# Will this change to a Trainium2 kernel pass its check?

The kernel runs 3 model parts in a row (whispe, codegen350, persimmon) on the 8 cores of one Trainium2 chip. It is written with Tile and Bass and kept as a source tree under src/, which a build step joins into one file. The check builds it, runs it in the instruction-level simulator with the race detector on, and compares the outputs with a reference. The source before the change passes.

## The change

~~~diff
--- a/src/schedule.py
+++ b/src/schedule.py
@@ -26,9 +26,7 @@
 def whispe_heads(K):
     A = first.HEADS
     K.act.preload_act_table_set("exp_and_others")
-    consts.warm(K, 40, 6)
-    vectors.quad_tables(K)
-    K.pe.wait_ge(K.sem.tq4, 2)
+    consts.warm(K, 44, 6)
     stats(K, 0)
     for i in (0, 1):
         norm_in.normalize(K, i)
@@ -61,8 +59,10 @@
     consts.warm(K, 8, 4)
     attention.score_half(K, A, 0, 0, 1, banks=(4, 6), after=0)
     K.pe.wait_ge(K.sem.mx, 2)
-    consts.warm(K, 14, 0)
+    consts.warm(K, 8, 0)
+    vectors.quad_tables(K)
     attention.maxima_row(K, A, 0, 0)
+    K.pe.wait_ge(K.sem.tq4, 2)
     attention.score_half(K, A, 1, 1, 0)
     vectors.later_vectors(K)
     K.pe.wait_ge(K.sem.aug, 12)
~~~

## Review

The change moves vectors.quad_tables and the tq4 wait later in whispe_heads. Where does src/ define and use quad_tables and the tq4 semaphore?

~~~text
$ grep -rnE 'quad_tables|tq4|tabq|quad' src
src/schedule.py:8:from src.common import attention, consts, exchange, quadnorm, stream, vectors
src/schedule.py:30:    vectors.quad_tables(K)
src/schedule.py:31:    K.pe.wait_ge(K.sem.tq4, 2)
src/schedule.py:102:    quadnorm.combine(K, 0)
src/schedule.py:105:    quadnorm.turn(K, 0, 0)
src/schedule.py:107:    quadnorm.combine(K, 1)
src/schedule.py:113:            quadnorm.turn(K, 1, 1)
src/schedule.py:118:    quadnorm.combine(K, 2)
src/schedule.py:125:            quadnorm.turn(K, 2, 2)
src/schedule.py:138:            quadnorm.combine(K, 3)
src/schedule.py:141:    quadnorm.turn(K, 3, 0)
src/schedule.py:147:    quadnorm.combine(K, 4)
src/schedule.py:157:    quadnorm.turn(K, 4, 1)
src/schedule.py:166:    K.pool.wait_ge(*quadnorm.arrived(K, 4))
src/schedule.py:217:    quadnorm.combine(K, 5)
src/schedule.py:220:    quadnorm.turn(K, 5, 2)
src/common/arena.py:35:    ("quad", [128, 4, 32], F32), ("mask_qk", [128, 128], BF), ("mask_kq", [128, 128], BF),
src/common/consts.py:14:        nc.vector.tensor_scalar(out=m.quad[:, j, :], in0=m.s32[:], scalar1=0.25, scalar2=None, op0=ALU.mult)
src/common/vectors.py:2:def quad_tables(K):
src/common/vectors.py:8:        K.act.copy(out=m.tableq[:, a : a + 2, :], in_=m.bank(a, 2).rearrange("p (a c) -> p a c", a=2)[:, :, 0:256]).then_inc(S.tq4, 1)
src/common/quadnorm.py:16:    K.pe.matmul(chain_bank(K, q)[:, 256:258], lhsT=m.quad[:].rearrange("k j t -> k (j t)"), rhs=m.mv[:, q, :], start=True, stop=True).then_inc(S.cmo, 1)
src/common/sems.py:10:    col colv tab tp4 tq4
src/whispe/ffn.py:1:from src.common import ffn, quadnorm
src/whispe/ffn.py:7:        K.pe.wait_ge(*quadnorm.arrived(K, b))
src/whispe/ffn.py:12:    ffn.up(K, 4 * b + m, m, K.mem.wu1, CHUNKS, lambda c: quadnorm.gathered(K, b, c))
src/whispe/oproj.py:1:from src.common import quadnorm
src/whispe/oproj.py:14:    out = quadnorm.chain_bank(K, b).bitcast(BF)[:, 640:896]
src/whispe/oproj.py:28:    S, m, out = K.sem, K.mem, quadnorm.chain_bank(K, b)[:, 0:256]
src/whispe/oproj.py:44:    quadnorm.read(K, b, m.z[:, b, :])
src/whispe/oproj.py:48:        K.dve.wait_ge(K.sem.tq4, 2)
src/whispe/oproj.py:49:    quadnorm.finish(K, b, m.z[:, b, :], m.tableq[:, 0, :], m.tableq[:, 1, :])
src/persimmon/norm.py:1:from src.common import quadnorm
src/persimmon/norm.py:5:    quadnorm.read(K, 5, K.mem.y[:, ROWS, :])
src/persimmon/norm.py:8:    quadnorm.finish(K, 5, K.mem.y[:, ROWS, :])
src/persimmon/ffn.py:1:from src.common import ffn, quadnorm
src/persimmon/ffn.py:11:        K.pe.wait_ge(*quadnorm.arrived(K, 5))
src/persimmon/ffn.py:12:    ffn.up(K, TILE0 + m, m, K.mem.w3, CHUNKS, lambda c: quadnorm.gathered(K, 2, c))
src/codegen350/norm.py:1:from src.common import quadnorm
src/codegen350/norm.py:4:    quadnorm.read(K, 3 + b, K.mem.y[:, b, :])
src/codegen350/norm.py:7:    quadnorm.finish(K, 3 + b, m.y[:, b, :], m.tableq[:, 2, :], m.tableq[:, 3, :])
(45 lines in all)
~~~

What is the order in src/schedule.py around whispe_heads, before and after the moved lines?

~~~text
$ cat -n src/schedule.py | sed -n '1,80p'
1	from src.codegen350 import config as second
2	from src.codegen350 import ffn as ffn2
3	from src.codegen350 import loads as loads2
4	from src.codegen350 import norm as norm2
5	from src.codegen350 import out as out2
6	from src.codegen350 import qkv as qkv2
7	from src.codegen350 import tables
8	from src.common import attention, consts, exchange, quadnorm, stream, vectors
9	from src.common.exchange import SENT, SHARED
10	from src.persimmon import config as third
11	from src.persimmon import ffn as ffn3
12	from src.persimmon import fuse
13	from src.persimmon import loads as loads3
14	from src.persimmon import norm as norm3
15	from src.persimmon import out as out3
16	from src.whispe import config as first
17	from src.whispe import ffn as ffn1
18	from src.whispe import loads as loads1
19	from src.whispe import norm_in, oproj, qkv
20	from src.whispe import out as out1
21	def prelude(K):
22	    consts.vectors(K)
23	    consts.units(K)
24	    consts.masks(K)
25	    consts.first_columns(K)
26	def whispe_heads(K):
27	    A = first.HEADS
28	    K.act.preload_act_table_set("exp_and_others")
29	    consts.warm(K, 40, 6)
30	    vectors.quad_tables(K)
31	    K.pe.wait_ge(K.sem.tq4, 2)
32	    stats(K, 0)
33	    for i in (0, 1):
34	        norm_in.normalize(K, i)
35	        norm_in.turn(K, i)
36	    consts.warm(K, 12, 6)
37	    stats(K, 1)
38	    norm_in.gain(K, 0)
39	    for i in (2, 3):
40	        norm_in.normalize(K, i)
41	        norm_in.turn(K, i)
42	    stats(K, 2)
43	    qkv.project(K, 0)
44	    norm_in.gain(K, 1)
45	    keep(K, 0)
46	    for i in (4, 5):
47	        norm_in.normalize(K, i)
48	        norm_in.turn(K, i)
49	    qkv.project(K, 1)
50	    norm_in.gain(K, 2)
51	    keep(K, 1)
52	    qkv.project(K, 2)
53	    keep(K, 2)
54	    exchange.hello(K)
55	    tables.widen(K)
56	    K.pe.wait_ge(K.sem.hev, 20)
57	    K.pe.wait_ge(K.sem.hevv, 4)
58	    K.pe.wait_ge(K.sem.qe, 8)
59	    attention.score_half(K, A, 0, 0, 0)
60	    K.pe.wait_ge(K.sem.qe, 9)
61	    consts.warm(K, 8, 4)
62	    attention.score_half(K, A, 0, 0, 1, banks=(4, 6), after=0)
63	    K.pe.wait_ge(K.sem.mx, 2)
64	    consts.warm(K, 14, 0)
65	    attention.maxima_row(K, A, 0, 0)
66	    attention.score_half(K, A, 1, 1, 0)
67	    vectors.later_vectors(K)
68	    K.pe.wait_ge(K.sem.aug, 12)
69	def stats(K, b):
70	    for i in (2 * b, 2 * b + 1):
71	        norm_in.stats(K, i)
72	def keep(K, b):
73	    for x in range(3):
74	        qkv.keep(K, b, x)
75	def whispe_rounds(K):
76	    A = first.HEADS
77	    ahead = {(0, 1): (1, 1), (0, 4): (2, 0), (1, 1): (2, 1)}
78	    for b in range(3):
79	        for k in range(6):
80	            attention.piece(K, A, b, b, k)
~~~

The lists show quad_tables at src/common/vectors.py line 2, tq4 incremented at line 8, waits on tq4 at schedule.py line 31 and whispe/oproj.py line 48, and tableq read in whispe and codegen350. Which banks, semaphores and engines do quad_tables and later_vectors use in vectors.py?

~~~text
$ cat -n src/common/vectors.py | sed -n '1,60p'
1	from src.common.kit import BF, rows_of
2	def quad_tables(K):
3	    S, m = K.sem, K.mem
4	    for a in range(4):
5	        K.pe.matmul(m.bank(a)[:, 0:256], lhsT=m.spread[rows_of(a)][0:4], rhs=m.vecq[rows_of(a)][0:4], start=True, stop=True).then_inc(S.tp4, 1)
6	    for a in (0, 2):
7	        K.act.wait_ge(S.tp4, a + 2)
8	        K.act.copy(out=m.tableq[:, a : a + 2, :], in_=m.bank(a, 2).rearrange("p (a c) -> p a c", a=2)[:, :, 0:256]).then_inc(S.tq4, 1)
9	def later_vectors(K):
10	    S, m = K.sem, K.mem
11	    out = m.bank(7).bitcast(BF)
12	    for v in range(4):
13	        part = m.vecb[:, v:256:2] if v < 2 else m.vecb[:, 128 * (v - 2) : 128 * (v - 1)]
14	        ins = K.pe.transpose(out[:, 32 * v : 32 * v + 24], part, m.ident[0:24, 0:24])
15	    ins.then_inc(S.col, 1)
16	    K.dve.wait_ge(S.col, 1)
17	    K.dve.tensor_copy(out=m.colb[:], in_=out[:, 0:128].rearrange("p (v r) -> p v r", v=4)[:, :, 0:24]).then_inc(S.colv, 1)
~~~

The schedule lines show that score_half uses banks=(4, 6) at line 62 and maxima_row follows quad_tables in the change. Which banks, engines and semaphores do score_half and maxima_row use in src/common/attention.py?

~~~text
$ cat -n src/common/attention.py | sed -n '1,70p'
1	from dataclasses import dataclass
2	from src.common.kit import ACT, ALU, AX, BF, block, heads
3	SCALE = 0.125
4	@dataclass(frozen=True)
5	class Attention:
6	    keys: int
7	    causal: bool
8	    piece0: dict
9	    score_banks: tuple
10	    mix_bank: int
11	    def chunks(self, b):
12	        return min(2 * b + 2, self.keys // 128) if self.causal else self.keys // 128
13	    def first(self, b, k):
14	        return max(0, 128 * k - 256 * b) if self.causal else 0
15	def score_half(K, A, r, b, T, banks=None, after=None):
16	    S, m, banks = K.sem, K.mem, banks or A.score_banks
17	    q0 = 256 * b + 128 * T
18	    top = q0 + 128 if A.causal else A.keys
19	    out = [m.bank(banks[h], 2 if A.keys > 512 else 1) for h in range(2)]
20	    K.pe.wait_ge(S.mx, 4 * r + 2 * T if after is None else after)
21	    spans = [(k, min(top, k + 512)) for k in range(0, top, 512)]
22	    for k0, k1 in spans:
23	        for h in range(2):
24	            last = not A.causal and k1 == top
25	            ins = K.pe.matmul(out[h][:, k0:k1], lhsT=m.qn[heads(h), q0 : q0 + 128], rhs=m.kn[heads(h), k0:k1], start=True, stop=not A.causal or k1 < top)
26	            if last:
27	                ins.then_inc(S.sc, 1)
28	    if A.causal:
29	        for h in range(2):
30	            K.pe.matmul(out[h][:, q0:top], lhsT=m.ident[:], rhs=m.mask_qk[:], start=False, stop=True).then_inc(S.sc, 1)
31	    K.dve.wait_ge(S.sc, 4 * r + 2 * T + 2)
32	    width = 1024 if A.keys > 512 else 512
33	    step = (banks[1] - banks[0]) * 512 // width
34	    first = banks[0] * 512 // width
35	    both = m.psum[:].rearrange("q (x k) -> q x k", k=width)[:, first : first + step + 1 : step, 0:top]
36	    K.dve.tensor_reduce(out=m.mcol[:, r % 2, T::2], in_=both, axis=AX.X, op=ALU.max, negate=True).then_inc(S.mx, 2)
37	def maxima_row(K, A, r, b, bank=None):
38	    S, m, n = K.sem, K.mem, A.piece0[r]
39	    out = m.bank(4 + n % 2 if bank is None else bank).bitcast(BF)[64:65, 0:512]
40	    K.pe.wait_ge(S.mx, 4 * r + 4)
41	    if n >= 2 and bank is None:
42	        K.pe.wait_ge(S.ex, n - 1)
43	    for i in range(4):
44	        ins = K.pe.transpose(out[:, 128 * i : 128 * i + 128], m.mcol[:, r % 2, i : i + 1], m.ident[:])
45	    ins.then_inc(S.mr, 1)
46	    K.act.wait_ge(S.mr, r + 1)
47	    K.act.copy(out=m.qa[64:65, :, block(b)], in_=out.rearrange("o (h q) -> o h q", h=2)).then_inc(S.mq, 1)
48	def piece(K, A, r, b, k):
49	    S, m, n, f = K.sem, K.mem, A.piece0[r] + k, A.first(b, k)
50	    bank = m.bank(4 + n % 2)
51	    if k == 0:
52	        K.pe.wait_ge(S.mq, r + 1)
53	    if n >= 2:
54	        K.pe.wait_ge(S.ex, n - 1)
55	    diagonal = A.causal and 128 * k >= 256 * b
56	    K.pe.matmul(bank[:, 0:256], lhsT=m.ident[:], rhs=m.qn[:, 0:256], start=True, stop=True)
57	    for h in range(2):
58	        at = 256 * h + f
59	        ins = K.pe.matmul(bank[:, at : 256 * h + 256], lhsT=m.ka[:, h, 128 * k : 128 * k + 128], rhs=m.qa[:, h, 256 * b + f : 256 * b + 256], start=True, stop=not diagonal)
60	        if diagonal:
61	            ins = K.pe.matmul(bank[:, at : at + 128], lhsT=m.ident[:], rhs=m.mask_kq[:], start=False, stop=True)
62	    ins.then_inc(S.s2, 1)
63	    K.act.wait_ge(S.s2, n + 1)
64	    if n >= 4:
65	        K.act.wait_ge(S.av, n - 3)
66	    both = bank.rearrange("k (h q) -> k h q", h=2)
67	    K.act.activation(out=m.pT[:, n % 4, :, f:256], in_=both[:, :, f:256], func=ACT.Exp, scale=SCALE).then_inc(S.ex, 1)
68	def values(K, A, r, b, k):
69	    S, m, n = K.sem, K.mem, A.piece0[r] + k
70	    bank = m.bank(A.mix_bank)
~~~

The files show that quad_tables writes banks 0 to 3 columns 0:256 on K.pe without a wait, and that score_half and maxima_row take banks. The hazards are banks 0 to 3 against score tiles, tq4 and ACT order, and tableq readers. The attention lines show that score banks come from A.score_banks when no banks are given, with piece0 choosing the maxima bank. Which numbers do the Attention configurations give for score_banks, mix_bank, keys and piece0?

~~~text
$ grep -rnE 'Attention\(|HEADS|score_banks|mix_bank|piece0' src
src/schedule.py:27:    A = first.HEADS
src/schedule.py:76:    A = first.HEADS
src/schedule.py:156:    A = second.HEADS
src/common/attention.py:8:    piece0: dict
src/common/attention.py:9:    score_banks: tuple
src/common/attention.py:10:    mix_bank: int
src/common/attention.py:16:    S, m, banks = K.sem, K.mem, banks or A.score_banks
src/common/attention.py:38:    S, m, n = K.sem, K.mem, A.piece0[r]
src/common/attention.py:49:    S, m, n, f = K.sem, K.mem, A.piece0[r] + k, A.first(b, k)
src/common/attention.py:69:    S, m, n = K.sem, K.mem, A.piece0[r] + k
src/common/attention.py:70:    bank = m.bank(A.mix_bank)
src/common/attention.py:87:    rows = m.bank(A.mix_bank)[:, 0:260].rearrange("q (g c) -> q g c", g=4)
src/common/attention.py:88:    K.dve.wait_ge(S.av, A.piece0[r] + A.chunks(b))
src/whispe/config.py:4:HEADS = Attention(keys=768, causal=False, piece0={0: 0, 1: 6, 2: 12}, score_banks=(0, 2), mix_bank=6)
src/whispe/oproj.py:6:from src.whispe.config import HEADS, load
src/whispe/oproj.py:9:    mix(K, HEADS, b, b)
src/codegen350/config.py:6:HEADS = Attention(keys=512, causal=True, piece0={3: 18, 4: 22}, score_banks=(2, 3), mix_bank=7)
src/codegen350/ffn.py:1:from src.codegen350.config import CHUNKS, HEADS, ROUND, load
src/codegen350/ffn.py:21:    out = m.bank(HEADS.mix_bank).bitcast(BF)[:, 640:896]
src/codegen350/ffn.py:29:    mix(K, HEADS, ROUND[b], b)
~~~

The schedule shows that norm_in now runs before quad_tables instead of after it. Which banks, semaphores and engines do norm_in.stats, normalize, turn and gain use?

~~~text
$ cat -n src/whispe/norm_in.py | sed -n '1,60p'
1	from src.common.kit import ACT, ALU, BF, EPS, block
2	from src.common.stream import landed
3	from src.whispe.config import load
4	def stats(K, i):
5	    S, m = K.sem, K.mem
6	    st, mv, rstd = m.stat1[:, i], m.mv1[:, i, :], m.rstd1[:, i : i + 1]
7	    K.dve.wait_ge(*landed(K, load(f"x{i}")))
8	    for g in range(2):
9	        ins = K.dve.bn_stats(out=st[:, g, :], in_=m.x[:, i, 512 * g : 512 * g + 512])
10	    ins.then_inc(S.dv, 1)
11	    K.dve.wait_ge(S.dv, 2 * i + 1)
12	    K.dve.bn_aggr(out=mv, in_=st.rearrange("p g s -> p (g s)")).then_inc(S.dv, 1)
13	    K.dve.wait_ge(S.dv, 2 * i + 2)
14	    K.dve.tensor_scalar(out=rstd, in0=mv[:, 1:2], scalar1=EPS, scalar2=None, op0=ALU.add).then_inc(S.st, 1)
15	    K.pool.wait_ge(S.st, i + 1)
16	    K.pool.tensor_tensor(out=rstd, in0=rstd, in1=m.half[:], op=ALU.pow).then_inc(S.pw1, 1)
17	def normalize(K, i):
18	    S, m = K.sem, K.mem
19	    K.dve.wait_ge(S.pw1, i + 1)
20	    x = m.x[:, i, :]
21	    K.dve.tensor_scalar(out=x, in0=x, scalar1=m.mv1[:, i, 0:1], scalar2=m.rstd1[:, i : i + 1], op0=ALU.subtract, op1=ALU.mult).then_inc(S.nrm, 1)
22	def turned(K, b):
23	    return K.mem.bank(2 * (b % 2), 2).bitcast(BF).rearrange("p (c t) -> p c t", c=8)
24	def turn(K, i):
25	    S, m, b = K.sem, K.mem, i // 2
26	    K.pe.wait_ge(S.nrm, i + 1)
27	    if b == 2 and i % 2 == 0:
28	        K.pe.wait_ge(S.hev, 8)
29	    for c in range(8):
30	        j, u = divmod(c, 2)
31	        at = 128 * (i % 2)
32	        ins = K.pe.transpose(turned(K, b)[:, c, at : at + 128], m.x[:, i, 256 * j + u : 256 * (j + 1) : 2], m.ident[:])
33	    ins.then_inc(S.tr, 1)
34	def gain(K, b):
35	    S, m = K.sem, K.mem
36	    engines = (K.act,) if b < 2 else (K.act, K.dve)
37	    for eng in engines:
38	        eng.wait_ge(S.tr, 2 * b + 2)
39	    for c in range(8):
40	        j, u = divmod(c, 2)
41	        g, bias = m.cola[:, u, j : j + 1], m.cola[:, u, 4 + j : 5 + j]
42	        out, src = m.h1[:, c, block(b)], turned(K, b)[:, c, :]
43	        if b == 2 and c >= 4:
44	            K.dve.tensor_scalar(out=out, in0=src, scalar1=g, scalar2=bias, op0=ALU.mult, op1=ALU.add).then_inc(S.hevv, 1)
45	        else:
46	            K.act.activation(out=out, in_=src, func=ACT.Identity, scale=g, bias=bias).then_inc(S.hev, 1)
47	def wait_chunk(K, b, c):
48	    if b < 2:
49	        K.pe.wait_ge(K.sem.hev, 8 * b + c + 1)
50	    elif c >= 4:
51	        K.pe.wait_ge(K.sem.hevv, c - 3)
52	    else:
53	        K.pe.wait_ge(K.sem.hev, 16 + c + 1)
~~~

The schedule shows that qkv.project and qkv.keep run before the new place of quad_tables, with waits on hev, hevv and qe. Which banks do they fill and who reads them in src/whispe/qkv.py?

~~~text
$ cat -n src/whispe/qkv.py | sed -n '1,60p'
1	from src.common.kit import ACT, block, halves_first, heads
2	from src.common.stream import landed
3	from src.whispe.config import load
4	from src.whispe.norm_in import wait_chunk
5	def bank_qk(K, b):
6	    return K.mem.bank(4 + b % 2)
7	def bank_v(K, b):
8	    return K.mem.bank(6 + b % 2)[:, 0:256]
9	def project(K, b):
10	    S, m, o = K.sem, K.mem, bank_qk(K, b)
11	    if b == 2:
12	        K.pe.wait_ge(S.qe, 3)
13	    for x, (w, name) in enumerate(((m.wq1, "wq"), (m.wk1, "wk"))):
14	        K.pe.wait_ge(*landed(K, load(name)))
15	        for c in range(8):
16	            if x == 0:
17	                wait_chunk(K, b, c)
18	            ins = K.pe.matmul(o[:, 256 * x : 256 * x + 256], lhsT=w[:, c, :], rhs=m.h1[:, c, block(b)], start=c == 0, stop=c == 7)
19	        ins.then_inc(S.q, 1)
20	    K.pe.wait_ge(*landed(K, load("wv")))
21	    for T in range(2):
22	        out, at = bank_v(K, b)[:, 128 * T : 128 * T + 128], 256 * b + 128 * T
23	        K.pe.matmul(out, lhsT=m.ones[0:1, 0:128], rhs=m.bv1[:], start=True, stop=False)
24	        for c in range(8):
25	            ins = K.pe.matmul(out, lhsT=m.h1[:, c, at : at + 128], rhs=m.wv1[:, c, :], start=False, stop=c == 7)
26	    ins.then_inc(S.q, 1)
27	def keep(K, b, x):
28	    S, m = K.sem, K.mem
29	    K.act.wait_ge(S.q, 3 * b + max(x + 1, 2))
30	    if x == 2:
31	        K.act.copy(out=m.v[:, 2 * b : 2 * b + 2, :, 0:64], in_=bank_v(K, b).rearrange("p (T h c) -> p T h c", T=2, h=2)).then_inc(S.qe, 1)
32	        return
33	    dst, apart = ((m.qn, m.qa), (m.kn, m.ka))[x]
34	    bias = m.cola[:, 2 + x, 8:9]
35	    out = dst[:, block(b)]
36	    src = bank_qk(K, b)[:, 256 * x : 256 * x + 256]
37	    if x == 0:
38	        out, src = halves_first(out), src.rearrange("q (s T p) -> q s T p", s=8, T=2)
39	    K.act.activation(out=out, in_=src, func=ACT.Identity, bias=bias).then_inc(S.qe, 1)
40	    if b == 0:
41	        K.pool.wait_ge(S.pw1, 6)
42	    K.pool.wait_ge(S.qe, 3 * b + x + 1)
43	    for h in range(2):
44	        K.pool.tensor_copy(out=apart[0:64, h, block(b)], in_=dst[heads(h), block(b)]).then_inc(S.aug, 1)
~~~

The list shows reads of tableq at src/whispe/oproj.py line 49 behind a DVE wait on tq4 at line 48. What is the condition for that wait?

~~~text
$ cat -n src/whispe/oproj.py | sed -n '1,60p'
1	from src.common import quadnorm
2	from src.common.attention import mix
3	from src.common.exchange import HERE, deal_tokens
4	from src.common.kit import ALU, BF, quarter, rows_of
5	from src.common.stream import landed
6	from src.whispe.config import HEADS, load
7	def deal_mix(K, b):
8	    S, m = K.sem, K.mem
9	    mix(K, HEADS, b, b)
10	    K.pool.wait_ge(S.mix, b + 1)
11	    deal_tokens(K, m.mixg[:, b], m.mix[:, b], S.r_mix[b])
12	def turn(K, b):
13	    S, m = K.sem, K.mem
14	    out = quadnorm.chain_bank(K, b).bitcast(BF)[:, 640:896]
15	    if b == 0:
16	        K.pe.wait_ge(S.colv, 2)
17	    elif b == 1:
18	        K.pe.wait_ge(S.mix, 3)
19	    else:
20	        K.pe.wait_ge(S.hs, 1)
21	    K.pe.wait_ge(S.r_mix[b], HERE)
22	    for s in range(8):
23	        ins = K.pe.transpose(out[:, 32 * s : 32 * s + 32], m.mixg[:, b, s, :], m.ident[0:32, 0:32])
24	    ins.then_inc(S.mt, 1)
25	    K.dve.wait_ge(S.mt, b + 1)
26	    K.dve.tensor_copy(out=m.mixgT[:, b % 2], in_=out.rearrange("p (s t) -> p s t", s=8)).then_inc(S.mg, 1)
27	def project(K, b):
28	    S, m, out = K.sem, K.mem, quadnorm.chain_bank(K, b)[:, 0:256]
29	    if b == 0:
30	        for j in range(4):
31	            K.dve.wait_ge(*landed(K, load(f"xq{j}")))
32	    K.pe.wait_ge(S.mg, b + 1)
33	    for j in range(4):
34	        K.pe.matmul(out[rows_of(j)], lhsT=m.ones[0:1, 0:32], rhs=m.bo1[0:1, quarter(j)], start=True, stop=False)
35	    for s in range(8):
36	        if b == 0 and s % 2 == 0:
37	            K.pe.wait_ge(*landed(K, load(f"wo{s // 2}")))
38	        for j in range(4):
39	            ins = K.pe.matmul(out[rows_of(j)], lhsT=m.mixgT[:, b % 2, s, :], rhs=m.wo1[:, s, quarter(j)], start=False, stop=s == 7)
40	    ins.then_inc(S.zp, 1)
41	    K.dve.wait_ge(S.zp, b + 1)
42	    K.dve.tensor_tensor(out=m.z[:, b, :], in0=out, in1=m.xq[:, b, :], op=ALU.add).then_inc(S.zc, 1)
43	    K.dve.wait_ge(S.zc, b + 1)
44	    quadnorm.read(K, b, m.z[:, b, :])
45	def finish(K, b):
46	    m = K.mem
47	    if b == 0:
48	        K.dve.wait_ge(K.sem.tq4, 2)
49	    quadnorm.finish(K, b, m.z[:, b, :], m.tableq[:, 0, :], m.tableq[:, 1, :])
~~~

Banks 0 to 3 are score tiles at config.py line 4. Who else touches vecq, spread, tableq, tp4 and the mx count?

~~~text
$ grep -rnE 'vecq|spread|tableq|S\.tp4|S\.mx|sem\.mx|sem\.tq4|S\.tq4' src
src/schedule.py:31:    K.pe.wait_ge(K.sem.tq4, 2)
src/schedule.py:63:    K.pe.wait_ge(K.sem.mx, 2)
src/common/arena.py:39:    ("vecq", [128, 256], BF), ("spread", [128, 128], BF), ("tableq", [128, 4, 256], BF),
src/common/consts.py:30:        nc.gpsimd.tensor_copy(out=m.spread[rows][0:4].rearrange("p (j t) -> p j t", j=4), in_=unit)
src/common/consts.py:41:        load(m.vecq[rows_of(a)][0:4], ins[n].rearrange("(j c) -> j c", j=4))
src/common/vectors.py:5:        K.pe.matmul(m.bank(a)[:, 0:256], lhsT=m.spread[rows_of(a)][0:4], rhs=m.vecq[rows_of(a)][0:4], start=True, stop=True).then_inc(S.tp4, 1)
src/common/vectors.py:7:        K.act.wait_ge(S.tp4, a + 2)
src/common/vectors.py:8:        K.act.copy(out=m.tableq[:, a : a + 2, :], in_=m.bank(a, 2).rearrange("p (a c) -> p a c", a=2)[:, :, 0:256]).then_inc(S.tq4, 1)
src/common/attention.py:20:    K.pe.wait_ge(S.mx, 4 * r + 2 * T if after is None else after)
src/common/attention.py:36:    K.dve.tensor_reduce(out=m.mcol[:, r % 2, T::2], in_=both, axis=AX.X, op=ALU.max, negate=True).then_inc(S.mx, 2)
src/common/attention.py:40:    K.pe.wait_ge(S.mx, 4 * r + 4)
src/whispe/oproj.py:48:        K.dve.wait_ge(K.sem.tq4, 2)
src/whispe/oproj.py:49:    quadnorm.finish(K, b, m.z[:, b, :], m.tableq[:, 0, :], m.tableq[:, 1, :])
src/codegen350/norm.py:7:    quadnorm.finish(K, 3 + b, m.y[:, b, :], m.tableq[:, 2, :], m.tableq[:, 3, :])
~~~

The oproj lines pass tableq to quadnorm.finish after a DVE wait on tq4. Which engine reads tableq in src/common/quadnorm.py?

~~~text
$ cat -n src/common/quadnorm.py | sed -n '1,60p'
1	from src.common.exchange import HERE, gather
2	from src.common.kit import ALU, BF, EPS
3	DV0 = 12
4	def chain_bank(K, q):
5	    return K.mem.bank(7 if q in (0, 2) else 6)
6	def read(K, q, src):
7	    S, st, mv = K.sem, K.mem.stat[:, q, :], K.mem.mv[:, q, :]
8	    K.dve.bn_stats(out=st, in_=src).then_inc(S.dv, 1)
9	    K.dve.wait_ge(S.dv, DV0 + 4 * q + 1)
10	    K.dve.bn_aggr(out=mv, in_=st).then_inc(S.dv, 1)
11	    K.dve.wait_ge(S.dv, DV0 + 4 * q + 2)
12	    K.dve.scalar_tensor_tensor(out=mv[:, 1:2], in0=mv[:, 0:1], scalar=mv[:, 0:1], in1=mv[:, 1:2], op0=ALU.mult, op1=ALU.add).then_inc(S.cmb, 1)
13	def combine(K, q):
14	    S, m = K.sem, K.mem
15	    K.pe.wait_ge(S.cmb, q + 1)
16	    K.pe.matmul(chain_bank(K, q)[:, 256:258], lhsT=m.quad[:].rearrange("k j t -> k (j t)"), rhs=m.mv[:, q, :], start=True, stop=True).then_inc(S.cmo, 1)
17	def finish(K, q, src, gain=None, bias=None):
18	    S, m = K.sem, K.mem
19	    mom = chain_bank(K, q)[:, 256:258]
20	    cent, out, var, rstd = m.cent[:, q % 2, :], m.hq[:, q % 2, :], m.var[:, q : q + 1], m.rstd[:, q : q + 1]
21	    K.dve.wait_ge(S.cmo, q + 1)
22	    K.dve.tensor_scalar(out=var, in0=mom[:, 0:1], scalar1=mom[:, 0:1], scalar2=mom[:, 1:2], op0=ALU.mult, op1=ALU.subtract).then_inc(S.dv, 1)
23	    K.dve.wait_ge(S.dv, DV0 + 4 * q + 3)
24	    K.dve.tensor_scalar(out=var, in0=var, scalar1=-1.0, scalar2=EPS, op0=ALU.mult, op1=ALU.add).then_inc(S.vr, 1)
25	    K.pool.wait_ge(S.vr, q + 1)
26	    K.pool.tensor_tensor(out=rstd, in0=var, in1=m.half[:], op=ALU.pow).then_inc(S.pw, 1)
27	    if gain is not None:
28	        K.dve.scalar_tensor_tensor(out=cent, in0=src, scalar=mom[:, 0:1], in1=gain, op0=ALU.subtract, op1=ALU.mult).then_inc(S.dv, 1)
29	        K.dve.wait_ge(S.dv, DV0 + 4 * q + 4)
30	    K.dve.wait_ge(S.pw, q + 1)
31	    if q >= 2:
32	        K.dve.wait_ge(S.tq, q - 1)
33	    if gain is not None:
34	        K.dve.scalar_tensor_tensor(out=out, in0=cent, scalar=rstd, in1=bias, op0=ALU.mult, op1=ALU.add).then_inc(S.hq, 1)
35	    else:
36	        K.dve.tensor_scalar(out=out, in0=src, scalar1=mom[:, 0:1], scalar2=rstd, op0=ALU.subtract, op1=ALU.mult).then_inc(S.hq, 1)
37	def turn(K, q, slot):
38	    S, m = K.sem, K.mem
39	    out = chain_bank(K, q).bitcast(BF)[:, 640:896]
40	    K.pe.wait_ge(S.hq, q + 1)
41	    for u in range(2):
42	        t = K.pe.transpose(out[:, 128 * u : 128 * u + 128], m.hq[:, q % 2, u:256:2], m.ident[:])
43	    t.then_inc(S.tq, 1)
44	    K.act.wait_ge(S.tq, q + 1)
45	    K.act.copy(out=m.hT[:, q, :], in_=out).then_inc(S.hs, 1)
46	    K.pool.wait_ge(S.hs, q + 1)
47	    gather(K, m.every[:, slot], m.hT[:, q, :], S.r_h[q])
48	def gathered(K, slot, c):
49	    j, u = divmod(c, 2)
50	    at = 32 * (4 * u + j)
51	    return K.mem.every[:, slot, :, at : at + 32]
52	def arrived(K, q):
53	    return K.sem.r_h[q], HERE
~~~

The bank, count, queue and reader hazards are closed by the lines above. Does the check of the changed kernel agree?

## Verdict

1. The change moves quad_tables from before stats(K, 0) to before maxima_row, moves the PE wait on tq4 to before score_half(1, 1, 0), and changes two warm counts (44 and 8).
2. Banks 0 to 3, earlier data: the PE transposes of norm_in.turn fill them (norm_in.py 32). gain reads are covered by hev 20 and hevv 4 (schedule.py 56-57). score_half(0, 0, 0) fills pairs 0-1 and 2-3 (config.py 4); its DVE reduction raises mx to 2, and PE waits for 2 at line 63 before quad_tables.
3. Banks 0 to 3, later data: score_half(1, 1, 0) is the next writer there, behind tq4 2, so both ACT copies have ended. maxima_row uses bank 4 (piece0 0), and the T=1 scores and reduction use banks 4 to 7.
4. Counts: tp4 and tq4 have one incrementing line each (vectors.py 5, 8).
5. Queues: ACT takes both quad copies before the maxima copy; PE issues all four quad matmuls before waiting on mx 4, and the maxima transposes before tq4. No cycle results.
6. Readers: tableq is read on DVE behind tq4 2 (oproj.py 48).
7. Inputs: vecq and spread have no writers in src/ other than consts.py 30 and 41.
8. The weightiest risk, overwriting scores before their reduction, is closed by mx 2.

Forecast: passes.

## The check

~~~text
tile_stack_whispe_codegen350_persimmon.py: 33 modules, 1374 lines
Relative error of output 0 in the simulator: 3.332e-03
Relative error of output 1 in the simulator: 4.742e-03
Relative error of output 2 in the simulator: 5.692e-03
1 passed
~~~

## What the pass rests on

The check printed 1 passed, so the forecast holds. The changed order leaves the ACT copies of vectors.py line 8 and the score matmuls of attention.py line 25 on the same banks 0 to 3. Is the moved PE wait on tq4 what keeps them apart?

The PE wait for tq4 2, now directly before score_half(1, 1, 0), holds the score matmuls back until both ACT copies into tableq have read banks 0 to 3. Those matmuls otherwise wait only for mx 4, which DVE raises without waiting for these copies, and the maxima_row transposes between them wait for DVE alone. Without the wait, PE can overwrite the banks while ACT still reads them, so the race detector should report an unordered read and write.

~~~diff
--- a/src/schedule.py
+++ b/src/schedule.py
@@ -62,7 +62,6 @@
     consts.warm(K, 8, 0)
     vectors.quad_tables(K)
     attention.maxima_row(K, A, 0, 0)
-    K.pe.wait_ge(K.sem.tq4, 2)
     attention.score_half(K, A, 1, 1, 0)
     vectors.later_vectors(K)
     K.pe.wait_ge(K.sem.aug, 12)
~~~

Data race: the run likely ends with RaceCondition between the ACT copy at src/common/vectors.py line 8 reading PSUM banks 0 to 3 and the PE score matmul at src/common/attention.py line 25 writing them.

~~~text
tile_stack_whispe_codegen350_persimmon.py: 33 modules, 1373 lines
E   concourse.bass_interp.WorkerRaceCondition: Worker process crashed during simulation: 1 (exit code 1), 2 (exit code 1), 3 (exit code 1), 4 (exit code 1), 5 (exit code 1), 6 (exit code 1), 7 (exit code 1), 8 (exit code 1)
E   Worker 1 raised bass_rust.PsumBankConflict: PSUM bank conflict (core 0): PE WRITE(banks) and the earlier Activation READ(banks) both use PSUM bank 0, partitions 0-31, and nothing orders them: the earlier instruction is Activation instruction #49 and engine PE is only synchronized with Activation instructions through #48. Two engines may not access one 2048-byte PSUM bank within the same 32-partition quadrant at the same time, reads included and whether or not their bytes overlap (here partitions 0-127 on Activation and 0-127 on PE): the bank is one single-ported RAM per partition and the hardware does not arbitrate. On trn2 the NEFF runs to completion and NRT reports TRAINIUM_NC_ERROR_TYPE_PSUM_COLLISION (NRT_EXEC_COMPLETED_WITH_ERR, code 1004), a colliding read can return corrupted data and a colliding Activation or DVE write is mostly dropped; measured for every pairing of a PE write, an Activation read or write and a DVE read or write in one block, clean across quadrants and across banks. Order the two with a semaphore wait, or put them on different banks. (neuron-cc's schedul
E   Prior Instruction I-816 : ACT TensorCopy wait:S[tp4]>=2 out=[dt.bfloat16@timed_kernel/tableq_138_set:[[1024, 128], [1, 512]]] in=[dt.float32@banks_set:[[4096, 128], [512, 2], [1, 256]]]  update:S[tq4]++1 layer=timed_kernel
E   Current Instruction I-827 :  PE Matmult wait:S[mx]>=4 out=[dt.float32@banks_set:[[4096, 128], [1, 512]]] in=[dt.bfloat16@timed_kernel/kn_147_set:[[768, 64], [1, 512]], dt.bfloat16@timed_kernel/qn_146_set+256:[[768, 64], [1, 128]]] start_tensor_calc=True stop_tensor_calc=True tile_size=(64, 128) tile_position=(0, 0)  layer=timed_kernel
E   Prior READ AP: PhysicalAccessPattern(ap=[[4096, 128], [512, 2], [1, 256]], offset=0, dtype=dt.float32, dynamic_ap_info=None, memref='banks', memsetref='banks_set', shape_register=None, bass_ap=None)
E   Current WRITE AP: PhysicalAccessPattern(ap=[[4096, 128], [1, 512]], offset=0, dtype=dt.float32, dynamic_ap_info=None, memref='banks', memsetref='banks_set', shape_register=None, bass_ap=None)
E   Prior Instruction Traceback:
E     File "test_sim_stack_whispe_codegen350_persimmon.py", line 1161, in test_tile_stack_whispe_codegen350_persimmon
E       _rtest()
E     File "test_sim_stack_whispe_codegen350_persimmon.py", line 867, in test_tile_stack_whispe_codegen350_persimmon
E       _ret = tile_stack_whispe_codegen350_persimmon_kernel(tc, ins, outs)
E     File "src/main.py:24, in tile_stack_whispe_codegen350_persimmon_kernel
E       schedule__layers(K)
E     File "src/schedule.py:283, in schedule__layers
E       schedule__whispe_heads(K)
E     File "src/schedule.py:63, in schedule__whispe_heads
E       common_vectors__quad_tables(K)
E     File "src/common/vectors.py:8, in common_vectors__quad_tables
E       K.act.copy(out=m.tableq[:, a : a + 2, :], in_=m.bank(a, 2).rearrange("p (a c) -> p a c", a=2)[:, :, 0:256]).then_inc(S.tq4, 1)
E   Current Instruction Traceback:
E     File "test_sim_stack_whispe_codegen350_persimmon.py", line 1161, in test_tile_stack_whispe_codegen350_persimmon
E       _rtest()
E     File "test_sim_stack_whispe_codegen350_persimmon.py", line 867, in test_tile_stack_whispe_codegen350_persimmon
E       _ret = tile_stack_whispe_codegen350_persimmon_kernel(tc, ins, outs)
E     File "src/main.py:24, in tile_stack_whispe_codegen350_persimmon_kernel
E       schedule__layers(K)
E     File "src/schedule.py:283, in schedule__layers
E       schedule__whispe_heads(K)
E     File "src/schedule.py:65, in schedule__whispe_heads
E       common_attention__score_half(K, A, 1, 1, 0)
E     File "src/common/attention.py:25, in common_attention__score_half
E       ins = K.pe.matmul(out[h][:, k0:k1], lhsT=m.qn[common_kit__heads(h), q0 : q0 + 128], rhs=m.kn[common_kit__heads(h), k0:k1], start=True, stop=not A.causal or k1 < top)
E   (The other workers' errors are in this exception's `raised`, and on stderr.)
1 failed
~~~

## Why

In the changed src/schedule.py, quad_tables writes columns 0:256 of PSUM banks 0 to 3 on PE after the wait for mx 2, which the DVE reduction of score_half(0, 0, 0) raises. ACT copies those columns into tableq and raises tq4 once per copy; PE waits for tq4 2 before score_half(1, 1, 0) writes the same banks. That version passed. With only the PE wait on tq4 removed from src/schedule.py, Worker 1 raised PsumBankConflict on bank 0, between the ACT copy at src/common/vectors.py line 8 and the PE matmul at src/common/attention.py line 25. No run isolates the mx wait. In both passing versions PE waited for tq4 2 between quad_tables and PE's next write to banks 0 to 3; the version without that wait failed.

Read before the verdict: src/schedule.py:1-80, src/common/vectors.py:1-60, src/common/attention.py:1-70, src/whispe/norm_in.py:1-60, src/whispe/qkv.py:1-60, src/whispe/oproj.py:1-60, src/common/quadnorm.py:1-60.
